# Will this change to a Trainium2 kernel pass its check?

The kernel runs 3 model parts in a row (falcon3, mt5d, qwen306) on the 8 cores of one Trainium2 chip. It is written with Tile and Bass and kept as a source tree under src/, which a build step joins into one file. The check builds it, runs it in the instruction-level simulator with the race detector on, and compares the outputs with a reference. The source before the change passes.

## The change

~~~diff
--- a/src/common/arena.py
+++ b/src/common/arena.py
@@ -6,8 +6,9 @@
 BANK = 2048
 ALIGN = 32
 class Buf:
-    def __init__(self, name, shape, dtype, first, last, rows=P):
+    def __init__(self, name, shape, dtype, first, last, rows=P, inside=None):
         self.name, self.shape, self.dtype, self.first, self.last, self.rows = name, shape, dtype, first, last, rows
+        self.inside = inside
     @property
     def nbytes(self):
         n = mybir.dt.size(self.dtype)
@@ -50,7 +51,8 @@
     def __init__(self, tc, stack, bufs):
         self.bufs = {b.name: b for b in bufs}
         assert len(self.bufs) == len(bufs), "two buffers share a name"
-        self.offsets = pack(bufs)
+        self.offsets = pack([b for b in bufs if not b.inside])
+        self.offsets.update({b.name: self.offsets[b.inside[0]] + b.inside[1] for b in bufs if b.inside})
         self.pool = stack.enter_context(tc.sbuf_pool(name="arena", bufs=1))
         self.psum = stack.enter_context(tc.psum_pool(name="banks", bufs=1))
         self.made, self.count = {}, 0
--- a/src/falcon3/plan.py
+++ b/src/falcon3/plan.py
@@ -11,7 +11,7 @@
     "falcon3_w_up": (None, EVERY),
     "falcon3_w_down": (EVERY, None),
 }
-GU_LAST = ("C2", "C2", "C2", "C2")
+GU_LAST = ("C2", "C2", "C3", "C3")
 def bufs():
     out = [
         Buf("f.x", (2, WIDTH), BF, "in", "qkv"),
@@ -50,8 +50,8 @@
         n = width(i)
         out += [
             Buf(f"f.hid{i}", (HID_CHUNKS, n), BF, "C0" if i else "gu0", "C3" if i else "C2"),
-            Buf(f"f.part{i}", (CHUNKS, n), BF, "C2" if i else "C0", "C4" if i else "C3"),
-            Buf(f"f.parts{i}", (8, 2, n), BF, "C2" if i else "gu2", "C5" if i else "C3"),
+            Buf(f"f.part{i}", (CHUNKS, n), BF, "C2" if i else "C0", "C4" if i else "C2"),
+            Buf(f"f.parts{i}", (8, 2, n), BF, "C2" if i else "gu2", "C5" if i else "C2"),
             Buf(f"f.x2b{i}", (2, n), BF, "C1", "C5"),
             Buf(f"f.x2s{i}", (8, 2, n), BF, "C3" if i else "C1", "end"),
             Buf(f"f.y{i}", (WIDTH,), BF, "C5", "end", rows=n),
--- a/src/mt5d/plan.py
+++ b/src/mt5d/plan.py
@@ -8,13 +8,13 @@
 LATE = "C2"
 GATES = ("C2", "C3", "C4")
 def bufs():
-    out = [Buf(f"m.{w}", (CHUNKS, 128), BF, "C1" if w == "w_cq" else "gu0", "C1" if w in ("w_ck", "w_cv") else "end") for w in HEADS]
+    out = [Buf(f"m.{w}", (CHUNKS, 128), BF, "gu0" if w in HEADS[:3] else "C1", "C1" if w in ("w_ck", "w_cv") else "end") for w in HEADS]
     out += [
-        Buf("m.mem", (SOURCE // 128, 768), BF, "gu0", "C1"),
-        Buf("m.memT", (CHUNKS, SOURCE), BF, "C0", "C1"),
+        Buf("m.mem", (SOURCE // 128, 768), BF, "C1", "C1"),
+        Buf("m.memT", (CHUNKS, SOURCE), BF, "C1", "C1"),
         Buf("m.ckT", (SOURCE,), BF, "C0", "end"),
         Buf("m.cv", (SOURCE // 128, 128), BF, "C0", "end"),
-        Buf("m.w_o", (CHUNKS, 768), BF, "gu0", "end"),
+        Buf("m.w_o", (CHUNKS, 768), BF, "C1", "end"),
         Buf("m.w_co", (CHUNKS, 768), BF, LATE, "end"),
         Buf("m.w_gu", (2, CHUNKS, 256), BF, LATE, "end"),
         Buf("m.w_dn", (HID_CHUNKS, 768), BF, LATE, "end"),
@@ -55,11 +55,12 @@
 def memory(dst, k):
     return [(dst[:], k.ins["mt5d_mem"][:, :].rearrange("(t p) d -> p t d", p=128))]
 def loads():
-    head = {w: Load("C1" if w == "w_cq" else "gu0", f"m.{w}", head_columns(w)) for w in HEADS}
+    head = {w: Load("gu0" if w in HEADS[:3] else "C1", f"m.{w}", head_columns(w)) for w in HEADS}
     return [
-        *(head[w] for w in ("w_k", "w_q", "w_v", "w_ck", "w_cv")),
-        Load("gu0", "m.mem", memory),
-        Load("gu0", "m.w_o", rows("mt5d_w_o")),
+        *(head[w] for w in ("w_k", "w_q", "w_v")),
+        Load("C1", "m.mem", memory),
+        *(head[w] for w in ("w_ck", "w_cv")),
+        Load("C1", "m.w_o", rows("mt5d_w_o")),
         head["w_cq"],
         Load(LATE, "m.w_co", rows("mt5d_w_co")),
         Load(LATE, "m.w_gu", gate_up),
--- a/src/qwen306/attend.py
+++ b/src/qwen306/attend.py
@@ -7,7 +7,7 @@
     s = k.ps_wide(0, [P, keys], F32)
     for lo, hi in ((0, CACHE), (CACHE, keys)):
         for b in range(SEQS):
-            rhs = a["q.kT_past"][:, b, :] if lo == 0 else a["q.qkT"][:, 2, b : b + 1]
+            rhs = a[f"q.kT{b // 2}"][:, b % 2, :] if lo == 0 else a["q.qkT"][:, 2, b : b + 1]
             nc.tensor.matmul(s[:ROWS, lo:hi], lhsT=a["q.qz"][:, b, :], rhs=rhs, start=b == 0, stop=b == SEQS - 1)
     p = attention.softmax(k, s[:ROWS, :], ROWS, keys)
     yield 4.0, 2.0
--- a/src/qwen306/keys.py
+++ b/src/qwen306/keys.py
@@ -3,13 +3,13 @@
 from src.qwen306.config import BLOCKS, SCALE, SEQS
 def turn_cache(k):
     nc, a = k.nc, k.arena
-    for b in range(0, SEQS, 2):
+    for b in range(SEQS // 2):
         ps = k.ps(1, [P, 2, BLOCKS, P], BF)
         for i in range(2):
             for j in range(BLOCKS):
-                nc.tensor.transpose(ps[:, i, j, :], a["q.k_past"][:, b + i, j, :], k.c.ident[:])
-        out = a["q.kT_past"][:, b : b + 2, :].rearrange("p b (j c) -> p b j c", j=BLOCKS)
-        if b % 4:
+                nc.tensor.transpose(ps[:, i, j, :], a[f"q.k{b}"][:, i, j, :], k.c.ident[:])
+        out = a[f"q.kT{b}"][:].rearrange("p b (j c) -> p b j c", j=BLOCKS)
+        if b % 2:
             nc.vector.tensor_copy(out, ps[:])
         else:
             nc.scalar.copy(out, ps[:])
--- a/src/qwen306/plan.py
+++ b/src/qwen306/plan.py
@@ -13,11 +13,14 @@
     "qwen306_w_up": (None, EVERY),
     "qwen306_w_down": (EVERY, None),
 }
+PAIRS = SEQS // 2
+PAIR_BYTES = 2 * CACHE * 2
 def bufs():
     return [
-        Buf("q.k_past", (SEQS, BLOCKS, 128), BF, "C3", "C4"),
+        Buf("q.cache", (PAIRS + 1, 2 * CACHE), BF, "C3", "C5"),
+        *(Buf(f"q.k{i}", (2, BLOCKS, 128), BF, "C3", "C4", inside=("q.cache", PAIR_BYTES * (i + 1))) for i in range(PAIRS)),
+        *(Buf(f"q.kT{i}", (2, CACHE), BF, "C3", "C5", inside=("q.cache", PAIR_BYTES * i)) for i in range(PAIRS)),
         Buf("q.v_past", (SEQS, BLOCKS, 128), BF, "C4", "C5"),
-        Buf("q.kT_past", (SEQS, CACHE), BF, "C3", "C5"),
         Buf("q.w_q", (CHUNKS, 256), BF, "C3", "C4"),
         Buf("q.w_k", (CHUNKS, 128), BF, "C3", "C4"),
         Buf("q.w_v", (CHUNKS, 128), BF, "C3", "C4"),
@@ -50,11 +53,16 @@
         src = k.ins["qwen306_" + name][:, :, :, :].rearrange("b k (p j) e -> p (b k) j e", p=128)
         return [(dst[:, b : b + 8], src[:, b : b + 8]) for b in range(0, SEQS, 8)]
     return pairs
+def key_pair(i):
+    def pairs(dst, k):
+        src = k.ins["qwen306_k_past"][:, :, :, :].rearrange("b k (p j) e -> p (b k) j e", p=128)
+        return [(dst[:], src[:, 2 * i : 2 * i + 2])]
+    return pairs
 def gate_up(dst, k):
     return [(dst[:, i], k.ins[f"qwen306_w_{x}"][:, :].rearrange("(c p) n -> p c n", p=128)) for i, x in enumerate(("gate", "up"))]
 def loads():
     return [
-        Load("C3", "q.k_past", cache("k_past")),
+        *(Load("C3", f"q.k{i}", key_pair(i)) for i in range(PAIRS)),
         Load("C3", "q.w_k", rows("qwen306_w_k")),
         Load("C3", "q.w_q", rows("qwen306_w_q")),
         Load("C3", "q.w_v", rows("qwen306_w_v")),
--- a/src/schedule.py
+++ b/src/schedule.py
@@ -19,7 +19,7 @@
 from src.qwen306 import mlp as q_mlp
 from src.qwen306 import qkv as q_qkv
 LATENCY = 4.0
-SLOW = 10.0
+SLOW = 6.0
 def start(k):
     k.stream.enter("in")
     f_inputs.fetch(k)
@@ -54,13 +54,13 @@
         for n, _ in enumerate(f_mlp.part(k, 0, i, scales)):
             if i == 0 and n == 1:
                 scales[0] = f_wo.scales(k, 0)
-        if i == 2:
+        if i == 1:
             f_wo.project(k, 1)
 def lane_a(k):
     yield from f_down.parts(k, 0)
-    yield "dnA"
     yield 0, SLOW
     yield from f_down.total(k, 0)
+    yield "x2A"
     yield 0, SLOW
 def lane_b(k, scales):
     f_wo.normalise(k, 1)
@@ -107,8 +107,8 @@
     f_down.chain_part(k)
     k.c.make_pairs(k)
     q_keys.tables(k)
-    fill.add(then(m_memory.run(k), ["mem"]), "mem")
-    fill.add(then(lane_a(k), mt5_lane(k, 1)), "dnA", "self1")
+    fill.add(then(lane_a(k), mt5_lane(k, 1)), "x2A", "self1")
+    fill.add(then(late(k, "C1", m_memory.run(k)), ["mem"]), "mem")
     fill.add(then(lane_b(k, scales), mt5_lane(k, 2)), *(f"gu{i}" for i in range(PARTS)), "dnB")
     fill.add(then(late(k, "C3", q_keys.turn_cache(k)), ["keys"]), "keys")
     for lane in range(2):
@@ -125,12 +125,12 @@
     fill.chain(m_project.run(k, 0, a["m.w_o"], a["m.mixes0"], a["m.x0"], a["m.x1T0"], a["m.x1b0"]))
     fill.chain(m_cross.run(k, 0))
     fill.run(LATENCY)
-    fill.until("dnA", "gu0", "gu1", "gu2", "gu3")
+    fill.until("x2A", "gu0", "gu1")
     k.stream.enter("C3")
     fill.chain(m_project.run(k, 0, a["m.w_co"], a["m.cmixes0"], a["m.x1T0"], a["m.x2T0"], a["m.x2b0"]))
     fill.chain(m_mlp.run(k, 0))
     fill.run(LATENCY)
-    fill.until("dnB")
+    fill.until("gu2", "gu3", "dnB")
     k.stream.enter("C4")
     m_output.chain_total(k)
     fill.chain(q_qkv.run(k))
~~~

## Review

The change nests q.k and q.kT buffers inside q.cache, moves mt5d loads from gu0 to C1 and reorders lanes. The diff alters fill and lane order in src/schedule.py. What is the order of stages and stream.enter calls in lines 1 to 80 before the change?

~~~text
$ cat -n src/schedule.py | sed -n '1,80p'
1	from src.common import gains
2	from src.common.fill import Fill, gate
3	from src.falcon3 import attend as f_attend
4	from src.falcon3 import down as f_down
5	from src.falcon3 import inputs as f_inputs
6	from src.falcon3 import mlp as f_mlp
7	from src.falcon3 import qkv as f_qkv
8	from src.falcon3 import wo as f_wo
9	from src.falcon3.config import PARTS
10	from src.mt5d import cross as m_cross
11	from src.mt5d import memory as m_memory
12	from src.mt5d import mlp as m_mlp
13	from src.mt5d import output as m_output
14	from src.mt5d import project as m_project
15	from src.mt5d import selfattn as m_self
16	from src.mt5d.plan import GATES
17	from src.qwen306 import attend as q_attend
18	from src.qwen306 import keys as q_keys
19	from src.qwen306 import mlp as q_mlp
20	from src.qwen306 import qkv as q_qkv
21	LATENCY = 4.0
22	SLOW = 10.0
23	def start(k):
24	    k.stream.enter("in")
25	    f_inputs.fetch(k)
26	    k.c.load_tables(k)
27	    k.stream.enter("qkv")
28	    f_inputs.fetch_own(k)
29	    gains.load(k, "late", k.nc.gpsimd)
30	    gains.build(k, "early")
31	    f_inputs.normalise(k, 0)
32	    f_inputs.tables(k)
33	def falcon_attention(k):
34	    for name in "kq":
35	        f_qkv.turned(k, 0, name)
36	    p0 = f_attend.probabilities(k, 0)
37	    f_qkv.values(k, 0)
38	    f_inputs.normalise(k, 1)
39	    f_attend.mix(k, 0, p0)
40	    k.stream.enter("att")
41	    for name in "kq":
42	        f_qkv.turned(k, 1, name)
43	    f_qkv.values(k, 1)
44	    f_inputs.own_columns(k)
45	    gains.build(k, "late")
46	    f_wo.project(k, 0)
47	    k.stream.enter("wo")
48	    p1 = f_attend.probabilities(k, 1)
49	    f_attend.mix(k, 1, p1)
50	def falcon_mlp(k, scales):
51	    f_wo.normalise(k, 0)
52	    for i in range(PARTS):
53	        k.stream.enter(f"gu{i}")
54	        for n, _ in enumerate(f_mlp.part(k, 0, i, scales)):
55	            if i == 0 and n == 1:
56	                scales[0] = f_wo.scales(k, 0)
57	        if i == 2:
58	            f_wo.project(k, 1)
59	def lane_a(k):
60	    yield from f_down.parts(k, 0)
61	    yield "dnA"
62	    yield 0, SLOW
63	    yield from f_down.total(k, 0)
64	    yield 0, SLOW
65	def lane_b(k, scales):
66	    f_wo.normalise(k, 1)
67	    yield 0, 2.0
68	    scales[1] = f_wo.scales(k, 1)
69	    for i in range(PARTS):
70	        yield from f_mlp.part(k, 1, i, scales)
71	        yield f"gu{i}"
72	    yield 0, 2.0
73	    yield from f_down.parts(k, 1)
74	    yield "dnB"
75	    yield 0, SLOW
76	    yield from f_down.total(k, 1)
77	    yield 0, SLOW
78	def then(*gens):
79	    for g in gens:
80	        yield from g
~~~

In what order do stages and lanes run after line 80 of src/schedule.py?

~~~text
$ cat -n src/schedule.py | sed -n '80,146p'
80	        yield from g
81	def mt5_lane(k, lane):
82	    a = k.arena
83	    yield from gate(k, GATES[0])
84	    m_memory.clear(k, lane)
85	    yield from m_self.run(k, lane)
86	    yield 0, SLOW
87	    yield f"self{lane}"
88	    yield from gate(k, GATES[1])
89	    yield from m_project.run(k, lane, a["m.w_o"], a[f"m.mixes{lane}"], m_self.source(k, lane), a[f"m.x1T{lane}"], a[f"m.x1b{lane}"])
90	    yield from m_cross.run(k, lane)
91	    yield 0, SLOW
92	    yield from gate(k, GATES[2])
93	    yield from m_project.run(k, lane, a["m.w_co"], a[f"m.cmixes{lane}"], a[f"m.x1T{lane}"], a[f"m.x2T{lane}"], a[f"m.x2b{lane}"])
94	    yield from m_mlp.run(k, lane)
95	    yield 0, SLOW
96	    yield from m_output.total(k, lane)
97	    yield from m_output.write(k, lane)
98	def late(k, step, gen):
99	    yield from gate(k, step)
100	    yield from gen
101	def run(k):
102	    a, fill, scales = k.arena, Fill(k), {}
103	    start(k)
104	    falcon_attention(k)
105	    falcon_mlp(k, scales)
106	    k.stream.enter("C0")
107	    f_down.chain_part(k)
108	    k.c.make_pairs(k)
109	    q_keys.tables(k)
110	    fill.add(then(m_memory.run(k), ["mem"]), "mem")
111	    fill.add(then(lane_a(k), mt5_lane(k, 1)), "dnA", "self1")
112	    fill.add(then(lane_b(k, scales), mt5_lane(k, 2)), *(f"gu{i}" for i in range(PARTS)), "dnB")
113	    fill.add(then(late(k, "C3", q_keys.turn_cache(k)), ["keys"]), "keys")
114	    for lane in range(2):
115	        fill.add(late(k, "C6", f_down.output(k, lane)))
116	    fill.add(late(k, "C5", m_output.write(k, 0)))
117	    fill.run(LATENCY)
118	    k.stream.enter("C1")
119	    m_memory.clear(k, 0)
120	    f_down.chain_total(k, a["m.x0"][:])
121	    fill.chain(m_self.run(k, 0))
122	    fill.run(LATENCY)
123	    fill.until("mem")
124	    k.stream.enter("C2")
125	    fill.chain(m_project.run(k, 0, a["m.w_o"], a["m.mixes0"], a["m.x0"], a["m.x1T0"], a["m.x1b0"]))
126	    fill.chain(m_cross.run(k, 0))
127	    fill.run(LATENCY)
128	    fill.until("dnA", "gu0", "gu1", "gu2", "gu3")
129	    k.stream.enter("C3")
130	    fill.chain(m_project.run(k, 0, a["m.w_co"], a["m.cmixes0"], a["m.x1T0"], a["m.x2T0"], a["m.x2b0"]))
131	    fill.chain(m_mlp.run(k, 0))
132	    fill.run(LATENCY)
133	    fill.until("dnB")
134	    k.stream.enter("C4")
135	    m_output.chain_total(k)
136	    fill.chain(q_qkv.run(k))
137	    fill.until("keys")
138	    k.stream.enter("C5")
139	    fill.chain(q_attend.run(k))
140	    fill.run(LATENCY)
141	    k.stream.enter("C6")
142	    fill.chain(q_mlp.hidden(k))
143	    fill.run(LATENCY)
144	    k.stream.enter("C7")
145	    q_mlp.output(k)
146	    fill.finish()
~~~

The stages enter C0 to C7, and lines 110-116 queue lanes; lines 123, 128, 133 and 137 wait for labels. What do fill.run, fill.until, fill.chain and gate do, in which order do lanes step, and when does a label close?

~~~text
$ cat -n src/common/fill.py | sed -n '1,41p'
1	from src.common.steps import WHEN
2	class Fill:
3	    def __init__(self, k):
4	        self.k, self.now, self.threads, self.done, self.held = k, 0.0, [], set(), None
5	    def add(self, gen, *names):
6	        self.threads.append([gen, self.now, set(names)])
7	    def piece(self, thread):
8	        got = next(thread[0], None)
9	        self.held = thread if isinstance(got, tuple) and not got[1] else None
10	        if got is None:
11	            self.threads.remove(thread)
12	        elif isinstance(got, str):
13	            self.done.add(got)
14	        else:
15	            self.now += got[0]
16	            thread[1] = self.now + got[1]
17	    def run(self, us):
18	        end = self.now + us
19	        while self.now < end and self.threads:
20	            ready = [self.held] if self.held else [t for t in self.threads if t[1] <= self.now]
21	            if ready:
22	                self.piece(ready[0])
23	            else:
24	                self.now = min(end, min(t[1] for t in self.threads))
25	        self.now = max(self.now, end)
26	    def until(self, *names):
27	        for name in names:
28	            while name not in self.done:
29	                thread = self.held or next(t for t in self.threads if name in t[2])
30	                self.now = max(self.now, thread[1])
31	                self.piece(thread)
32	    def finish(self):
33	        while self.threads:
34	            self.run(1.0)
35	    def chain(self, gen):
36	        for cost, wait in gen:
37	            self.now += cost
38	            self.run(wait)
39	def gate(k, step):
40	    while WHEN[k.stream.step] < WHEN[step]:
41	        yield 0, 0.5
~~~

Fill picks the first ready thread in the order of add, keeps a thread held when its wait is 0, and until steps the held thread, else the first one added with the name, until the label is in done. What does stream.enter do with loads, and does it release or wait for anything?

~~~text
$ cat -n src/common/stream.py | sed -n '1,32p'
1	from concourse import mybir
2	from src.common.steps import STEPS
3	class Load:
4	    def __init__(self, step, buf, pairs, queue="sync"):
5	        self.step, self.buf, self.pairs, self.queue = step, buf, pairs, queue
6	class Stream:
7	    def __init__(self, k, loads):
8	        self.k, self.step, self.held = k, STEPS[0], None
9	        self.by_step = {s: [] for s in STEPS}
10	        for load in loads:
11	            self.by_step[load.step].append(load)
12	    def enter(self, step):
13	        self.step = step
14	        for load in self.by_step[step]:
15	            for dst, src in load.pairs(self.k.arena[load.buf], self.k):
16	                dma = getattr(self.k.nc, load.queue).dma_start(out=dst, in_=src)
17	                if self.held is not None and load.queue == "sync":
18	                    info = mybir.DependencyInfo(mybir.DependencyClass.Sync, mybir.DependencyReason.DATA)
19	                    self.k.tc.add_manual_dep(dma.ins, self.held.ins.name, info, reason="a send goes first")
20	                    self.held = None
21	    def hold(self, ready):
22	        self.held = ready
23	def rows(name, chunks=None, cols=None):
24	    def pairs(dst, k):
25	        src = k.ins[name][:, :].rearrange("(c p) n -> p c n", p=128)
26	        if chunks is not None:
27	            src = src[:, chunks[0] : chunks[1], :]
28	        if cols is not None:
29	            src, out = src[:, :, cols[0] : cols[1]], dst[:, :, cols[0] : cols[1]]
30	            return [(out, src)]
31	        return [(dst, src)]
32	    return pairs
~~~

The falcon3 plan is changed at GU_LAST, f.part0 and f.parts0. What first and last steps do the f buffers have, and which steps load the weights?

~~~text
$ cat -n src/falcon3/plan.py | sed -n '1,75p'
1	from src.common.arena import Buf
2	from src.common.stream import Load, rows
3	from src.common.types import BF, EVERY, F32
4	from src.falcon3.config import CHUNKS, FIRST, HID_CHUNKS, LANES, MLP_LANES, NEXT, NEXT_CHUNKS, PARTS, WIDTH, width
5	SHARDS = {
6	    "falcon3_w_q": (None, EVERY),
7	    "falcon3_w_k": (None, EVERY[:2]),
8	    "falcon3_w_v": (None, EVERY[:2]),
9	    "falcon3_w_o": (None, EVERY),
10	    "falcon3_w_gate": (None, EVERY),
11	    "falcon3_w_up": (None, EVERY),
12	    "falcon3_w_down": (EVERY, None),
13	}
14	GU_LAST = ("C2", "C2", "C2", "C2")
15	def bufs():
16	    out = [
17	        Buf("f.x", (2, WIDTH), BF, "in", "qkv"),
18	        Buf("f.junk", (WIDTH,), BF, "in", "qkv"),
19	        Buf("f.hT", (CHUNKS, 256), BF, "in", "qkv"),
20	        Buf("f.own", (2, 256), BF, "in", "att"),
21	        Buf("f.ownT", (2, 256), F32, "in", "gu2"),
22	        Buf("f.trig", (2, 2, 128), BF, "in", "in"),
23	        Buf("f.cos", (2, 256), F32, "in", "qkv"),
24	        Buf("f.sin", (2, 2, 256), F32, "in", "qkv"),
25	        Buf("f.w_k", (CHUNKS, 256), BF, "in", "qkv"),
26	        Buf("f.w_q", (CHUNKS, 256), BF, "in", "qkv"),
27	        Buf("f.w_v", (CHUNKS, 256), BF, "in", "qkv"),
28	        Buf("f.w_o", (CHUNKS, 256), BF, "in", "gu2"),
29	        Buf("f.w_dn", (HID_CHUNKS, WIDTH), BF, "wo", "C3"),
30	        Buf("f.kT", (2, 256), BF, "qkv", "att"),
31	        Buf("f.qT", (2, 256), BF, "qkv", "att"),
32	        Buf("f.v", (2, 256), BF, "qkv", "att"),
33	        Buf("f.partC", (NEXT_CHUNKS, FIRST), BF, "C0", "C1"),
34	        Buf("f.partsC", (8, NEXT_CHUNKS, FIRST), BF, "in", "C1"),
35	    ]
36	    for i in range(PARTS):
37	        out.append(Buf(f"f.gu{i}", (2, CHUNKS, 256), BF, ("in", "att", "wo", "wo")[i], GU_LAST[i]))
38	    for i, (lo, hi) in enumerate(LANES):
39	        n = hi - lo
40	        out += [
41	            Buf(f"f.mix{i}", (2, n), BF, "att", "wo"),
42	            Buf(f"f.mixes{i}", (CHUNKS, n), BF, "in", "gu2" if i else "wo"),
43	            Buf(f"f.x1T{i}", (2, n), F32, "wo", "C5"),
44	            Buf(f"f.x1b{i}", (2, n), BF, "wo", "C3" if i else "gu1"),
45	            Buf(f"f.x1s{i}", (CHUNKS, n), BF, "in", "C1"),
46	            Buf(f"f.sq{i}", (CHUNKS, n), BF, "C0" if i else "wo", "C1" if i else "gu2"),
47	            Buf(f"f.h{i}", (CHUNKS, n), BF, "C0" if i else "wo", GU_LAST[-1] if i else "gu3"),
48	        ]
49	    for i in range(len(MLP_LANES)):
50	        n = width(i)
51	        out += [
52	            Buf(f"f.hid{i}", (HID_CHUNKS, n), BF, "C0" if i else "gu0", "C3" if i else "C2"),
53	            Buf(f"f.part{i}", (CHUNKS, n), BF, "C2" if i else "C0", "C4" if i else "C3"),
54	            Buf(f"f.parts{i}", (8, 2, n), BF, "C2" if i else "gu2", "C5" if i else "C3"),
55	            Buf(f"f.x2b{i}", (2, n), BF, "C1", "C5"),
56	            Buf(f"f.x2s{i}", (8, 2, n), BF, "C3" if i else "C1", "end"),
57	            Buf(f"f.y{i}", (WIDTH,), BF, "C5", "end", rows=n),
58	        ]
59	    return out
60	def gate_up(part):
61	    def pairs(dst, k):
62	        cols = slice(part * 256, part * 256 + 256)
63	        views = [k.ins[f"falcon3_w_{x}"][:, :].rearrange("(c p) n -> p c n", p=128)[:, :, cols] for x in ("gate", "up")]
64	        return [(dst[:, i], v) for i, v in enumerate(views)]
65	    return pairs
66	def loads():
67	    out = [
68	        Load("qkv", "f.w_k", rows("falcon3_w_k")),
69	        Load("qkv", "f.w_q", rows("falcon3_w_q")),
70	        Load("qkv", "f.w_v", rows("falcon3_w_v")),
71	        Load("qkv", "f.w_o", rows("falcon3_w_o")),
72	    ]
73	    out += [Load(step, f"f.gu{i}", gate_up(i)) for i, step in enumerate(("qkv", "att", "wo", "wo"))]
74	    out.append(Load("wo", "f.w_dn", rows("falcon3_w_down", cols=(0, NEXT))))
75	    return out + [Load("C1", "f.w_dn", rows("falcon3_w_down", cols=(NEXT, WIDTH)))]
~~~

Those lines gave the loads in enter, and the spans: f.parts0 moves from C3 to C2, and f.x2b0 begins at C1. The lanes call f_down.parts and f_down.total. Which buffers do they use, with which yields, and in which order?

~~~text
$ cat -n src/falcon3/down.py | sed -n '1,56p'
1	from src.common import dense
2	from src.common.types import ALU, BF, F32, P, X
3	from src.falcon3.config import CHUNKS, FIRST, MLP_LANES, NEXT_CHUNKS, source, width
4	def chain_part(k):
5	    a = k.arena
6	    ps = k.ps(0, [P, NEXT_CHUNKS, FIRST], F32)
7	    hids = [x[:, 0:FIRST] for x in dense.chunks(a["f.hid0"])]
8	    for m in range(NEXT_CHUNKS):
9	        dense.turned(k, ps[:, m, :], a["f.w_dn"], hids, m * P)
10	    k.stream.hold(k.nc.vector.tensor_copy(a["f.partC"][:], ps[:]))
11	    k.ex.gather("f.partsC", "f.partC")
12	def chain_total(k, out):
13	    nc, a = k.nc, k.arena
14	    total = k.temp([P, NEXT_CHUNKS, FIRST], F32, "total")
15	    nc.vector.tensor_reduce(out=total[:], in_=a["f.partsC"][:].rearrange("p r c n -> p c n r"), axis=X, op=ALU.add)
16	    nc.vector.tensor_add(out, total[:], a["f.x1s0"][:, 0:NEXT_CHUNKS, 0:FIRST])
17	def parts(k, lane):
18	    nc, a, n = k.nc, k.arena, width(lane)
19	    hids = dense.chunks(a[f"f.hid{lane}"])
20	    per = 512 // n
21	    for group in range(CHUNKS // per):
22	        ps = k.ps(1, [P, per, n], F32)
23	        for i in range(per):
24	            dense.turned(k, ps[:, i, :], a["f.w_dn"], hids, (per * group + i) * P)
25	            yield n * 0.0048, 0
26	        out = a[f"f.part{lane}"][:, per * group : per * group + per, :]
27	        if group % 2:
28	            nc.vector.tensor_copy(out, ps[:])
29	        else:
30	            nc.scalar.copy(out, ps[:])
31	        yield 0, 0.1
32	    k.ex.scatter(f"f.parts{lane}", f"f.part{lane}")
33	def total(k, lane):
34	    nc, a, n = k.nc, k.arena, width(lane)
35	    src, tokens = source(lane)
36	    ps = k.ps(1, [P, 2, n], F32)
37	    for r in range(8):
38	        nc.tensor.matmul(ps[:], lhsT=k.c.ident[:], rhs=a[f"f.parts{lane}"][:, r], start=r == 0, stop=r == 7)
39	    nc.vector.tensor_add(a[f"f.x2b{lane}"][:], ps[:], a[f"f.x1T{src}"][:, :, tokens])
40	    k.ex.gather(f"f.x2s{lane}", f"f.x2b{lane}")
41	    yield n * 0.0087, 0.1
42	def output(k, lane):
43	    nc, a, n = k.nc, k.arena, width(lane)
44	    lo, hi = MLP_LANES[lane]
45	    x2 = a[f"f.x2s{lane}"][:].rearrange("p r c n -> p (r c) n")
46	    for half in range(2):
47	        ps = k.ps(1, [P, 8, P], BF)
48	        for c in range(8):
49	            nc.tensor.transpose(ps[:n, c, :], x2[:, 8 * half + c, :], k.c.ident[:])
50	        out = a[f"f.y{lane}"][:, 1024 * half : 1024 * half + 1024].rearrange("t (c e) -> t c e", c=8)
51	        if half:
52	            nc.vector.tensor_copy(out, ps[:n])
53	        else:
54	            nc.scalar.copy(out, ps[:n])
55	        yield 0.55, 0.1
56	    nc.sync.dma_start(out=k.outs[0][lo:hi, :], in_=a[f"f.y{lane}"][:])
~~~

m_memory.run now starts in C1 instead of C0. What does it read and write, with which costs and waits, and what does clear do?

~~~text
$ cat -n src/mt5d/memory.py | sed -n '1,32p'
1	from src.common import dense
2	from src.common.types import BF, F32, P
3	from src.mt5d.config import BLOCKS, CHUNKS
4	def run(k):
5	    nc, a = k.nc, k.arena
6	    mem, memT = a["m.mem"], a["m.memT"]
7	    for t in range(len(BLOCKS)):
8	        ps = k.ps(1, [P, CHUNKS, P], BF)
9	        for c in range(CHUNKS):
10	            nc.tensor.transpose(ps[:, c, :], mem[:, t, c * P : c * P + P], k.c.ident[:])
11	        out = memT[:, :, t * P : t * P + P]
12	        if t % 2:
13	            nc.vector.tensor_copy(out, ps[:])
14	        else:
15	            nc.scalar.copy(out, ps[:])
16	        yield 0.4, 0.1
17	    for lo, hi in ((0, 512), (512, 640)):
18	        ps = k.ps(1, [P, hi - lo], F32)
19	        dense.turned(k, ps[:], a["m.w_ck"], dense.chunks(memT[:, :, lo:hi]), 0)
20	        nc.scalar.copy(a["m.ckT"][:, lo:hi], ps[:])
21	        yield (hi - lo) * 0.003, 0.1
22	    for group in ((0, 1, 2, 3), (4,)):
23	        ps = k.ps(1, [P, len(group), P], F32)
24	        for i, t in enumerate(group):
25	            dense.straight(k, ps[:, i, :], a["m.w_cv"], dense.chunks(memT[:, :, t * P : t * P + P]), 0, P)
26	            yield 0.4, 0
27	        nc.vector.tensor_copy(a["m.cv"][:, group[0] : group[-1] + 1, :], ps[:])
28	        yield 0, 0.1
29	def clear(k, *lanes):
30	    for lane in lanes:
31	        for name in ("q", "cq"):
32	            k.nc.gpsimd.memset(k.arena[f"m.{name}{lane}"][:], 0.0)
~~~

Hazards named: (A) lane_a now heads the queue in C0, while f.w_dn columns from NEXT up load at C1 and f.x2b0 begins at C1; (B) f.part0 and f.parts0 end at C2 under sends; (C) q.kT over q.k. What are NEXT, MLP_LANES and PARTS?

~~~text
$ cat -n src/falcon3/config.py | sed -n '1,19p'
1	LANES = ((0, 128), (128, 256))
2	MLP_LANES = ((0, 128), (128, 256))
3	TOKENS = 256
4	WIDTH = 2048
5	CHUNKS = WIDTH // 128
6	HEAD = 256
7	OWN = 256
8	HID = 1024
9	HID_CHUNKS = HID // 128
10	PARTS = 4
11	NEXT = 768
12	NEXT_CHUNKS = NEXT // 128
13	FIRST = 16
14	SCALE = 0.0625
15	def source(lane):
16	    lo, hi = MLP_LANES[lane]
17	    return lo // 128, slice(lo % 128, lo % 128 + hi - lo)
18	def width(lane):
19	    return MLP_LANES[lane][1] - MLP_LANES[lane][0]
~~~

Hazard A, with n=128: chunks 0 to 3 take the clock to 2.458, the copy waits to 2.558, chunk 4 ends at 3.172, chunk 5 at 3.786, below 4.0, so chunk 6 (columns 768 on) also comes in C0. Hazard A also needs the columns that a chunk of parts reads. Which slice of the weight does dense.turned take for a given offset?

~~~text
$ cat -n src/common/dense.py | sed -n '1,10p'
1	def turned(k, ps, w, xs, col, start=True, stop=True, width=128):
2	    last = len(xs) - 1
3	    for c, x in enumerate(xs):
4	        k.nc.tensor.matmul(ps, lhsT=w[:, c, col : col + width], rhs=x, start=start and c == 0, stop=stop and c == last)
5	def straight(k, ps, w, xs, lo, hi, start=True, stop=True):
6	    last = len(xs) - 1
7	    for c, x in enumerate(xs):
8	        k.nc.tensor.matmul(ps, lhsT=x, rhs=w[:, c, lo:hi], start=start and c == 0, stop=stop and c == last)
9	def chunks(x):
10	    return [x[:, c, :] for c in range(x.shape[1])]
~~~

src/common/dense.py line 4 reads columns col to col+width, so chunk 6 reads 768 to 895. The outcome of hazard A depends on what the library does with a read of bytes that the tile has not been given. Where does lib/ check for such reads?

~~~text
$ grep -rnE 'uninit|unwritten|never.written|stale|read.before.write|not been written' lib/concourse
(library or docs, not printed)
~~~

lib/concourse/timeline_sim.py line 176 names check_uninitialized_reads. Which other lines state what that check tracks?

~~~text
$ grep -rnE 'check_uninitialized_reads|[Uu]ninitiali[sz]ed|another tensor' lib/concourse
(library or docs, not printed)
~~~

A run-time check on unwritten bytes, or another tensor's, exists in lib/concourse/bass_interp_rust.pyi line 462. Whether chunk 6 of parts is stopped at run time depends on the simulator's rule. What do the lines around 462 say about reads of unwritten bytes?

~~~text
$ cat -n lib/concourse/bass_interp_rust.pyi | sed -n '448,480p'
(library or docs, not printed)
~~~

The rule is shown: by default the interpreter's tracker raises where a read meets unwritten bytes or bytes that another tensor wrote. Chunk 6 of lane_a decides. Fit of the whole arena stays open. Does the check stop at the f.w_dn read?

## Verdict

1. The change puts lane_a first in Fill and gates m_memory.run on C1; it also nests the q.k and q.kT tiles, shortens f.part0 and f.parts0 and moves loads.
2. src/falcon3/plan.py line 74 loads f.w_dn columns 0 to 767 at wo; line 75 loads 768 to 2047 at C1. Nothing but the clock of fill.py keeps chunks 6 to 15 of f_down.parts behind the second load.
3. Before: in C0 memory takes 0.4, chunks 0 to 3 end at 2.858, memory takes 0.4 more, and chunks 4 and 5 end at 4.486, past 4.0. Chunk 6 follows the load.
4. Now: a chunk costs 128 x 0.0048 = 0.614. Chunks 0 to 3 end at 2.458, the wait gives 2.558, lane_b adds cost 0, chunks 4 and 5 end at 3.786. That is below 4.0 and the thread is held, so chunk 6 is emitted before enter("C1"). dense.py line 4 reads columns 768 to 895, unwritten through f.w_dn. A bad read likely fires.
5. f_down.total needs chunk 15, so f.x2b0 is not reached in C0.
6. q.kT{i} covers q.k{i-1}, whose transposes are emitted earlier; how Tile orders overlapping tiles was not read, so this is open.
7. Arena fit and the reuse of f.part0 and f.parts0 after C2 are open, weighed lower.

Forecast: bad read.

## The check

~~~text
tile_stack_falcon3_mt5d_qwen306.py: 39 modules, 1370 lines
E   concourse.bass_interp.WorkerFailure: Worker process crashed during simulation: 1 (exit code 1), 2 (exit code 1), 3 (exit code 1), 4 (exit code 1), 5 (exit code 1), 6 (exit code 1), 7 (exit code 1), 8 (exit code 1)
E   Worker 1 raised RuntimeError: Attempt to read data for sbuf tensor f_w_dn_518 (id: 60) accessed memory that's potentially conflicting with
E     - f_w_v_138 (debug: Some(OpDebugInfo(OpDebugInfoData { op_name: None, tensorizer_id: None, filename: Some("tile_stack_falcon3_mt5d_qwen306.py"), lineno: Some(79), bass_funcname: Some("common_arena__Arena.__getitem__"), kernel_name: Some("test_tile_stack_falcon3_mt5d_qwen306:timed_kernel"), 
E    [len(self.mem_ids) = 331]
E   caused by RuntimeError: in instruction I-4416: OpDebugInfo(OpDebugInfoData { op_name: None, tensorizer_id: None, filename: Some("tile_stack_falcon3_mt5d_qwen306.py"), lineno: Some(464), bass_funcname: Some("common_dense__turned"), kernel_name: Some("test_tile_stack_falcon3_mt5d_qwen306:timed_kernel"), 
E   (The other workers' errors are in this exception's `raised`, and on stderr.)
1 failed
~~~

## Finding the cause

The check stopped on f_w_dn at bytes last written as f_w_v, through common_dense__turned, which agrees with hazard A. The cure holds lane_a until the step whose enter emits the second f.w_dn load. Does the kernel pass once lane_a waits for C1?

The message names tensor f_w_dn, read in common_dense__turned, over bytes last written as f_w_v. src/falcon3/plan.py line 74 loads columns 0 to 767 of f.w_dn at wo and line 75 loads the rest at C1. The change adds lane_a ahead of m_memory.run and puts the latter behind the C1 gate, so lane_a takes the C0 budget of 4.0. With 0.614 a chunk and one wait of 0.1, chunk 5 ends at 3.786 and Fill emits chunk 6, columns 768 to 895, before enter("C1") emits the second load. The cause is that the costs of m_memory.run no longer fall in C0; before the change they left time for chunks 0 to 5 only.

~~~diff
--- a/src/schedule.py
+++ b/src/schedule.py
@@ -107,7 +107,7 @@
     f_down.chain_part(k)
     k.c.make_pairs(k)
     q_keys.tables(k)
-    fill.add(then(lane_a(k), mt5_lane(k, 1)), "x2A", "self1")
+    fill.add(then(late(k, "C1", lane_a(k)), mt5_lane(k, 1)), "x2A", "self1")
     fill.add(then(late(k, "C1", m_memory.run(k)), ["mem"]), "mem")
     fill.add(then(lane_b(k, scales), mt5_lane(k, 2)), *(f"gu{i}" for i in range(PARTS)), "dnB")
     fill.add(then(late(k, "C3", q_keys.turn_cache(k)), ["keys"]), "keys")
~~~

The read of f_w_dn over f_w_v should go away, since each chunk of f_down.parts for lane 0 follows both loads. lane_b fills C0 instead, with f.gu0 loaded at qkv. The kernel likely passes; the q.kT over q.k nesting, which this run did not reach, is the risk left.

~~~text
tile_stack_falcon3_mt5d_qwen306.py: 39 modules, 1370 lines
Relative error of output 0 in the simulator: 4.922e-03
Relative error of output 1 in the simulator: 7.880e-03
Relative error of output 2 in the simulator: 7.826e-03
1 passed
~~~

## Why

src/falcon3/plan.py loads f.w_dn in two parts: columns 0 to 767 at wo, the rest at C1. Before the change, the costs of m_memory.run in C0 carried chunk 5 of f_down.parts past 4.0. The change gates m_memory.run on C1; by the count chunk 5 then ends at 3.786, and chunk 6, columns 768 to 895, is emitted before the second load. The check stopped on a read of f_w_dn in common_dense__turned over bytes of f_w_v; with lane_a gated on C1 the kernel passed. The message names no chunk, and no run separates the new lane order from the gate on memory. To carry away: the kernel failed where the fill's clock let a chunk be emitted ahead of the load of its columns, and held where that load was emitted first.

Read before the verdict: src/schedule.py:1-80, src/schedule.py:80-146, src/common/fill.py:1-41, src/common/stream.py:1-32, src/falcon3/plan.py:1-75, src/falcon3/down.py:1-56, src/mt5d/memory.py:1-32, src/falcon3/config.py:1-19, src/common/dense.py:1-10, lib/concourse/bass_interp_rust.pyi:448-480.
